# Will this change to a Trainium2 kernel pass its check?

The kernel runs 4 model parts in a row (lintf, samvit, mingru, tinystar) on the 8 cores of one Trainium2 chip. It is written with Tile and Bass and kept as a source tree under src/, which a build step joins into one file. The check builds it, runs it in the instruction-level simulator with the race detector on, and compares the outputs with a reference. The source before the change passes.

## The change

~~~diff
--- a/src/common/arena.py
+++ b/src/common/arena.py
@@ -2,7 +2,7 @@
 from src.common.isa import BF16, F32
 STAGES = ("l_attend", "l_mlp", "s_attend", "s_mlp", "m_scan", "m_gates", "m_mlp", "t_attend", "t_mlp", "t_sum")
 SIZES = {
-    "const": 19968,
+    "const": 22016,
     "w1": 49152,
     "w2": 61440,
     "w3": 11264,
--- a/src/lintf/mlp.py
+++ b/src/lintf/mlp.py
@@ -49,14 +49,13 @@
     pace(p, 2, 3, t("l.xn"), h2)
     p.dve.after(here)
     return [product(p, slot, there[slot]) for slot in range(2)]
-def send(p, slot, side, part):
+def share(p, slot, side, part):
     t, bank = p.t, p.bank[PARTS[slot]]
     own = 1 - side if slot == 0 else side
     residual = t("l.x1z")[:, bass.ds(own, 1), :].rearrange("p a n -> p (a n)")
     bank.free = p.dve.after(part, p.residual, p.empty).tensor_tensor(t("l.q")[:, slot, :], bank.ap, residual, ALU.add)
-    (sent,) = exchange.swap(p, (f"q{slot}", t("l.qfar")[:, slot, :], t("l.q")[:, slot, :], bank.free))
-    return sent, [sent.there, bank.free]
-def output(p, slot, ready):
+    return f"q{slot}", t("l.qfar")[:, slot, :], t("l.q")[:, slot, :], bank.free
+def output(p, slot, swapped):
     t, s = p.t, slice(slot, slot + 1)
-    return p.dve.after(ready).tensor_tensor(t("l.y")[:, s, :], t("l.q")[:, s, :], t("l.qfar")[:, s, :], ALU.add)
+    return p.dve.after(swapped.there, swapped.ready).tensor_tensor(t("l.y")[:, s, :], t("l.q")[:, s, :], t("l.qfar")[:, s, :], ALU.add)
 
--- a/src/lintf/plan.py
+++ b/src/lintf/plan.py
@@ -1,6 +1,6 @@
 from src.common.arena import pack
 from src.common.isa import BF16, F32
-A, M, SAMVIT = "l_attend", "l_mlp", "s_mlp"
+A, M, SAMVIT, LAST = "l_attend", "l_mlp", "s_mlp", "m_mlp"
 PLAN = [
     *pack("const", 1024, (A, M), [
         ("l.wide_a", (2, 512), BF16),
@@ -18,10 +18,8 @@
         ("l.up", (128, 4, 1024), BF16),
         ("l.down", (128, 8, 512), BF16),
     ]),
-    *pack("w1", 32768, (M, SAMVIT), [
-        ("l.q", (128, 2, 512), BF16),
-        ("l.y", (128, 2, 512), BF16),
-    ]),
+    *pack("w1", 32768, (M, SAMVIT), [("l.q", (128, 2, 512), BF16)]),
+    *pack("const", 19968, (M, LAST), [("l.y", (128, 2, 512), BF16)]),
     *pack("w1", 36864, (A, M), [("l.x1z", (128, 2, 512), F32)]),
     *pack("act", 0, (A, M), [
         ("l.x", (128, 512), BF16),
--- a/src/samvit/mlp.py
+++ b/src/samvit/mlp.py
@@ -40,13 +40,12 @@
     xh = p.dve.after(xn).tensor_scalar(t("s.xh"), row, 0.5, None, ALU.mult)
     p.bank[2 * RESIDUAL].free = p.bank[2 * RESIDUAL + 1].free = xh
     return marks, xh
-def stage(p, heads, gap):
+def stage(p, heads):
     t = p.t
     p.stream.unpark("m.vec", "t.vec")
     x1 = projected(p, heads)
     spin(p, 4, 3)
     h2, xh = norm(p, x1)
-    gap()
     hid = up_gelu(p, t("s.hid"), t("s.h2T"), t("s.up"), t("s.cols"), C.BIAS_UP, (1, 7, 0), h2, [p.stream.mark("s.up0", "s.up1", "s.up2")] * 3, units=hidden(12), order=ORDER)
     roots(p)
     sent = []
--- a/src/schedule.py
+++ b/src/schedule.py
@@ -56,27 +56,24 @@
             parts = l_mlp.stage(p, l_mix.stage(p, k, q, states), lambda: s_attend.ahead(p), lambda: s_attend.prepare(p))
             norm.roots(p)
             p.dve.after(states.here)
-            rows, ready = l_mlp.send(p, 0, side, parts[0])
+            (rows,) = exchange.swap(p, l_mlp.share(p, 0, side, parts[0]))
             p.stream.through("s.up1", after=rows.ready)
-            late = lambda: rest.extend(l_mlp.send(p, 1, side, parts[1]))
             rest = []
-            qk = s_attend.stage(p, l_mlp.output(p, 0, ready), late)
+            qk = s_attend.stage(p, l_mlp.output(p, 0, rows), lambda: rest.append(l_mlp.share(p, 1, side, parts[1])))
             folds = m_windows.prepare(p)
             mT = s_scores.stage(p, qk)
-            (heads,) = exchange.swap(p, ("heads", t("s.other"), t("s.mT").rearrange("p j r -> p (j r)"), mT))
+            heads, others = exchange.swap(p, ("heads", t("s.other"), t("s.mT").rearrange("p j r -> p (j r)"), mT), rest[0])
             p.stream.through("m.wy", after=heads.ready)
             s_mlp.early(p, mT)
-            own = lambda rank: t("l.y")[:, 1 - rank // 4, :]
-            first_out = [(slots.by_rank(p.gathered["y0"]), own)]
-            other_work = lambda: rest.append(exchange.to_first(p, "y0", first_out, l_mlp.output(p, 1, rest[1])))
             p.dve.after(heads.here)
-            halves, tails = s_mlp.stage(p, heads, other_work)
+            halves, tails = s_mlp.stage(p, heads)
             p.stream.through("t.kn1", after=halves.ready)
             ready = m_windows.ahead(p)
             piece = m_windows.stage(p, folds, ready, halves.there)
             p.act.engine.preload_act_table(FN.Silu)
             pieces = exchange.gather(p, "pieces", t("m.pieces"), t("m.piece").rearrange("p k r -> p (k r)"), piece)
-            p.stream.through("m.wo1", after=[pieces.here, rows.here, rest[0].here, rest[2]])
+            p.stream.through("m.wo1", after=[pieces.here, rows.here, others.here])
+            y0 = l_mlp.output(p, 1, others)
             y1 = m_windows.rows(p, tails.there)
             t_query.ahead(p)
             p.dve.after(p.stream.mark("t.vec")).tensor_scalar(t("t.eighth"), t("t.rows")[0:2, :], 0.125, None, ALU.mult)
@@ -86,6 +83,8 @@
             norm.roots(p)
             trail = exchange.scatter(p, "trail", t("m.gT"), t("m.g"), g)
             p.stream.through("t.down", after=trail.ready)
+            own = lambda rank: t("l.y")[:, 1 - rank // 4, :]
+            exchange.to_first(p, "y0", [(slots.by_rank(p.gathered["y0"]), own)], y0)
             m_mlp.early(p, y1)
             t_keys.turn(p, range(5, 12), (3, 4, 5, 6))
             warm.spin(p, 1, 1)
~~~

## Review

The diff moves the q1 swap beside heads, the l.y tile to const 19968, and the y0 send behind the trail scatter in src/schedule.py. This look asks in which order src/schedule.py issues the stages, the exchanges and the stream calls around these hunks.

~~~text
$ cat -n src/schedule.py | sed -n '24,103p'
24	from src.tinystar import mlp as t_mlp
25	from src.tinystar import plan as t_plan
26	from src.tinystar import query as t_query
27	from src.tinystar import total as t_total
28	PLAN = [*consts.PLAN, *slots.PLAN, *l_plan.PLAN, *s_plan.PLAN, *m_plan.PLAN, *t_plan.PLAN]
29	def fill(p, core):
30	    s_small, s_weights = s_loads.batches(p, core)
31	    m_small, gates, m_wo, m_mlp_weights = m_loads.batches(p)
32	    t_small, keys, values, t_first, t_late = t_loads.batches(p, core)
33	    for small in (s_small, m_small, t_small):
34	        p.stream.park(small)
35	    for batches in (s_weights, gates, keys, m_wo, m_mlp_weights, t_first, values, t_late):
36	        p.stream.add(batches)
37	def run(tc, ins, outs):
38	    with ExitStack() as stack, tc.manual_schedule():
39	        p = Program(tc, ins, outs, PLAN, stack)
40	        t, nc = p.t, p.nc
41	        p.stream.add(l_loads.batches(p))
42	        side = nc.vector.snap(nc.vector.partition_id() // 4)
43	        p.gathered = slots.gathered(p)
44	        with p.section("stack"):
45	            p.stream.through("l.rows2")
46	            core = nc.sync.partition_id()
47	            fill(p, core)
48	            norm.roots(p)
49	            consts.make(p)
50	            nc.gpsimd.remote_dma_hostgen_rebase()
51	            k, mine = l_attend.stage(p)
52	            q, states = l_mix.summed(p, mine)
53	            s_attend.empty(p)
54	            p.stream.unpark("s.vec", "s.rows")
55	            p.stream.through("l.down1", after=states.ready)
56	            parts = l_mlp.stage(p, l_mix.stage(p, k, q, states), lambda: s_attend.ahead(p), lambda: s_attend.prepare(p))
57	            norm.roots(p)
58	            p.dve.after(states.here)
59	            rows, ready = l_mlp.send(p, 0, side, parts[0])
60	            p.stream.through("s.up1", after=rows.ready)
61	            late = lambda: rest.extend(l_mlp.send(p, 1, side, parts[1]))
62	            rest = []
63	            qk = s_attend.stage(p, l_mlp.output(p, 0, ready), late)
64	            folds = m_windows.prepare(p)
65	            mT = s_scores.stage(p, qk)
66	            (heads,) = exchange.swap(p, ("heads", t("s.other"), t("s.mT").rearrange("p j r -> p (j r)"), mT))
67	            p.stream.through("m.wy", after=heads.ready)
68	            s_mlp.early(p, mT)
69	            own = lambda rank: t("l.y")[:, 1 - rank // 4, :]
70	            first_out = [(slots.by_rank(p.gathered["y0"]), own)]
71	            other_work = lambda: rest.append(exchange.to_first(p, "y0", first_out, l_mlp.output(p, 1, rest[1])))
72	            p.dve.after(heads.here)
73	            halves, tails = s_mlp.stage(p, heads, other_work)
74	            p.stream.through("t.kn1", after=halves.ready)
75	            ready = m_windows.ahead(p)
76	            piece = m_windows.stage(p, folds, ready, halves.there)
77	            p.act.engine.preload_act_table(FN.Silu)
78	            pieces = exchange.gather(p, "pieces", t("m.pieces"), t("m.piece").rearrange("p k r -> p (k r)"), piece)
79	            p.stream.through("m.wo1", after=[pieces.here, rows.here, rest[0].here, rest[2]])
80	            y1 = m_windows.rows(p, tails.there)
81	            t_query.ahead(p)
82	            p.dve.after(p.stream.mark("t.vec")).tensor_scalar(t("t.eighth"), t("t.rows")[0:2, :], 0.125, None, ALU.mult)
83	            t_keys.turn(p, range(0, 5), (4, 5, 6, 7))
84	            warm.spin(p, 1, 2)
85	            g = m_scan.stage(p, pieces, ready)
86	            norm.roots(p)
87	            trail = exchange.scatter(p, "trail", t("m.gT"), t("m.g"), g)
88	            p.stream.through("t.down", after=trail.ready)
89	            m_mlp.early(p, y1)
90	            t_keys.turn(p, range(5, 12), (3, 4, 5, 6))
91	            warm.spin(p, 1, 1)
92	            y2 = m_mlp.stage(p, trail)
93	            t_query.prepare(p, pieces.here)
94	            q, k, hT = t_query.stage(p, y2)
95	            outs = [(slots.by_fours(p.gathered[name]), lambda rank, name=name: t("m." + name)) for name in ("y1", "y2")]
96	            mT = t_attend.stage(p, q, k, hT, lambda: exchange.to_first(p, "y1y2", outs, [y1, m_mlp.output(p)]))
97	            h2 = t_mlp.project(p, mT)
98	            h2s = exchange.gather(p, "h2s", t("t.h2s"), t("t.h2T").rearrange("p k r -> p (k r)"), h2)
99	            for name in ("y1", "y2"):
100	                p.foreign += [(m.sem, m.count, p.gathered[name]) for m in h2s.ready]
101	            t_mlp.rows(p)
102	            warm.spin(p, 6, 2)
103	            part = t_mlp.stage(p, h2s)
~~~

src/schedule.py showed the old y0 work inside s_mlp.stage, before t.kn1 and m.wo1; the new output reads l.q and l.qfar after the m.wo1 call on line 79, whose waits lose rest[2]. This look asks how exchange.swap, scatter and to_first issue transfers and what here, there and ready mean, since the diff calls them.

~~~text
$ cat -n src/common/exchange.py | sed -n '1,80p'
1	from concourse.libnrt import CoreAddress, get_dma_mask_from_physical, logical_to_physical_core_id
2	from concourse.replica_groups import get_cc_xor_peer_info
3	from src.common.isa import GROUP
4	from src.common.lanes import Mark
5	CORES_PER_NODE = 128
6	TO_FIRST = 4 * 16 + 4 * 8
7	class Sent:
8	    def __init__(self, here, there, ready):
9	        self.here, self.there, self.ready = here, there, ready
10	def _semaphores(p, name):
11	    return [p.tc.alloc_semaphore(f"{name}_{end}", fresh=True) for end in ("in", "out")]
12	def _track(p, arrived, n, dst, sent, m, src, ready):
13	    p.foreign += [(arrived, n, dst), (sent, m, src)]
14	    return Sent(Mark(sent, m), Mark(arrived, n), flat(ready))
15	def flat(marks):
16	    if isinstance(marks, (list, tuple)):
17	        return [m for part in marks for m in flat(part)]
18	    return [] if marks is None else [marks]
19	def _broadcast(p, name, dst, src, ready, **how):
20	    arrived, sent = _semaphores(p, name)
21	    pool, last = p.nc.gpsimd, flat(ready)
22	    p.pool.after(last[:-1])
23	    if not p.entered:
24	        how["bir_kernel_barrier"], p.entered = GROUP, True
25	    trigger = pool.remote_dma_broadcast_einops(dst, src, remote_sem=arrived, local_sem=sent, **how)
26	    if last:
27	        trigger.wait_op(last[-1].sem, last[-1].count, "sem-ge")
28	    return _track(p, arrived, trigger.ins.remote_sem_inc(), dst, sent, pool.remote_dma_broadcast_local_sem_inc, src, ready)
29	def gather(p, name, every, mine, ready, pattern="R p f -> S p R f"):
30	    return _broadcast(p, name, every, mine, ready, repeat=pattern)
31	def scatter(p, name, out, mine, ready, pattern="R p S f -> S p R f", **sizes):
32	    return _broadcast(p, name, out, mine, ready, rearrange=pattern, sizes=sizes or None)
33	def swap(p, *sends):
34	    ends = [_semaphores(p, name) for name, *_ in sends]
35	    pool = p.nc.gpsimd
36	    for arm in pool.switch_core_id(n=CORES_PER_NODE):
37	        peer = get_cc_xor_peer_info(arm.logical, 4)
38	        for (arrived, sent), (_, theirs, mine, ready) in zip(ends, sends):
39	            for m in flat(ready):
40	                pool.wait_ge(m.sem, m.count)
41	            pool.remote_dma(theirs, mine, remote_sem=arrived, local_sem=sent, pid=peer.peer_pid, routing_id=peer.peer_routing_id, dma_engine_mask=peer.peer_dma_mask)
42	    n = bin(peer.peer_dma_mask).count("1")
43	    return [_track(p, arrived, n, theirs, sent, n, mine, ready) for (arrived, sent), (_, theirs, mine, ready) in zip(ends, sends)]
44	def share(p, name, slots, mine, ready):
45	    ends = [_semaphores(p, f"{name}{k}") for k in range(2)]
46	    pool, sent = p.nc.gpsimd, ends[0][1]
47	    for arm in pool.switch_core_id(n=CORES_PER_NODE):
48	        peer, self_ = get_cc_xor_peer_info(arm.logical, 4), CoreAddress.from_physical(logical_to_physical_core_id(arm.logical))
49	        slot = 1 - arm.logical % 8 // 4
50	        for m in flat(ready):
51	            pool.wait_ge(m.sem, m.count)
52	        for pid, rid, mask in ((peer.peer_pid, peer.peer_routing_id, peer.peer_dma_mask), (self_.pnc, self_.rid, 0xFFFF & ~peer.peer_dma_mask)):
53	            pool.remote_dma(slots[slot], mine, remote_sem=ends[slot][0], local_sem=sent, pid=pid, routing_id=rid, dma_engine_mask=mask)
54	    n = bin(peer.peer_dma_mask).count("1")
55	    p.foreign += [(ends[k][0], n, slots[k]) for k in range(2)] + [(sent, 16, mine)]
56	    return [Mark(end[0], n) for end in ends], Mark(sent, 16)
57	def to_first(p, name, pieces, ready):
58	    arrived, sent = _semaphores(p, name)
59	    pool = p.nc.gpsimd
60	    for arm in pool.switch_core_id(n=CORES_PER_NODE):
61	        rank = arm.logical % 8
62	        here, there = (logical_to_physical_core_id(k) for k in (arm.logical, arm.logical - rank))
63	        first, mask = CoreAddress.from_physical(there), get_dma_mask_from_physical(here, there)
64	        for m in flat(ready):
65	            pool.wait_ge(m.sem, m.count)
66	        for gathered, mine in pieces:
67	            pool.remote_dma(gathered[rank], mine(rank), remote_sem=arrived, local_sem=sent, pid=first.pnc, routing_id=first.rid, dma_engine_mask=mask)
68	        own = len(pieces) * bin(mask).count("1")
69	        if rank:
70	            pool.nop().then_inc(arrived, len(pieces) * TO_FIRST)
71	        if own < len(pieces) * 16:
72	            pool.nop().then_inc(sent, len(pieces) * 16 - own)
73	    for gathered, mine in pieces:
74	        p.foreign += [(arrived, len(pieces) * TO_FIRST, gathered), (sent, len(pieces) * 16, mine(0))]
75	    return Mark(sent, len(pieces) * 16)
~~~

The diff moves l.y to const and leaves l.q at w1 32768, so the neighbours in both arenas decide whether the bytes are shared. This look asks which pack lines in src place tiles in const or w1, and at which offsets and stages.

~~~text
$ grep -rnE 'pack\("(const|w1)"|"const"|def pack|SIZES|qfar' src
src/tinystar/plan.py:5:    *pack("const", 4608, ("s_attend", S), [
src/tinystar/plan.py:11:    *pack("const", 15616, (FIRST, S), [
src/tinystar/plan.py:22:    *pack("w1", 36864, ("m_scan", A), [
src/samvit/plan.py:5:    *pack("const", 7360, (FIRST, M), [
src/common/slots.py:7:    ("l.qfar", (128, 2, 512), BF16),
src/common/slots.py:15:]) + pack("const", 5504, ("l_attend", "t_sum"), [("t.all", (96, 8, 96), BF16)])
src/common/arena.py:4:SIZES = {
src/common/arena.py:5:    "const": 19968,
src/common/arena.py:14:for _name, _size in SIZES.items():
src/common/arena.py:15:    START[_name] = sum(SIZES[k] for k in START)
src/common/arena.py:16:TOTAL = sum(SIZES.values())
src/common/arena.py:18:def pack(region, start, span, items):
src/common/arena.py:26:    assert at <= SIZES[region], f"{region}: {at} bytes packed, {SIZES[region]} in the region"
src/common/consts.py:5:PLAN = pack("const", 0, (FIRST, LAST), [
src/mingru/plan.py:5:    *pack("const", 1024, ("s_attend", M), [
src/mingru/plan.py:19:    *pack("w1", 0, ("m_scan", M), [
src/lintf/mlp.py:57:    (sent,) = exchange.swap(p, (f"q{slot}", t("l.qfar")[:, slot, :], t("l.q")[:, slot, :], bank.free))
src/lintf/mlp.py:61:    return p.dve.after(ready).tensor_tensor(t("l.y")[:, s, :], t("l.q")[:, s, :], t("l.qfar")[:, s, :], ALU.add)
src/lintf/plan.py:5:    *pack("const", 1024, (A, M), [
src/lintf/plan.py:13:    *pack("w1", 0, (A, M), [
src/lintf/plan.py:21:    *pack("w1", 32768, (M, SAMVIT), [
src/lintf/plan.py:25:    *pack("w1", 36864, (A, M), [("l.x1z", (128, 2, 512), F32)]),
~~~

The greps listed w1 packs in src/mingru/plan.py line 19 from m_scan and src/tinystar/plan.py line 22; exchange.py line 75 showed to_first returning the sent mark, line 43 swap returning each Sent. This look asks which w1 tiles of mingru cover l.q's bytes from 32768 to 34816 at m_scan.

~~~text
$ cat -n src/mingru/plan.py | sed -n '1,60p'
1	from src.common.arena import pack
2	from src.common.isa import BF16, F32
3	FIRST, A, G, M, T = "l_attend", "m_scan", "m_gates", "m_mlp", "t_attend"
4	PLAN = [
5	    *pack("const", 1024, ("s_attend", M), [
6	        ("m.tall", (6, 128), BF16),
7	        ("m.wide", (1, 512), BF16),
8	        ("m.rows", (1, 512), BF16),
9	        ("m.cols", (128, 15), F32),
10	        ("m.fold", (128, 64), BF16),
11	        ("m.order", (64, 40), BF16),
12	    ]),
13	    *pack("w3", 0, (FIRST, M), [
14	        ("m.wy", (128, 4, 128), BF16),
15	        ("m.wu", (128, 4, 128), BF16),
16	        ("m.wf", (128, 4, 128), BF16),
17	        ("m.wo", (128, 8, 512), BF16),
18	    ]),
19	    *pack("w1", 0, ("m_scan", M), [
20	        ("m.gate", (128, 4, 1536), BF16),
21	        ("m.up", (128, 4, 1536), BF16),
22	        ("m.down", (128, 12, 512), BF16),
23	    ]),
24	    *pack("act", 0, (A, T), [("m.y1", (64, 768), BF16)]),
25	    *pack("act", 2048, (A, M), [
26	        ("m.xq", (128, 4, 40), BF16),
27	        ("m.sq", (128, 4, 40), BF16),
28	        ("m.xg", (128, 4, 40), F32),
29	        ("m.root", (128, 40), F32),
30	        ("m.piece", (128, 4, 40), BF16),
31	    ]),
32	    *pack("act", 5120, (A, M), [
33	        ("m.th", (128, 320), F32),
34	        ("m.keep", (128, 320), F32),
35	        ("m.feed", (128, 320), F32),
36	        ("m.trail", (128, 320), F32),
37	        ("m.side", (128, 320), F32),
38	        ("m.g", (128, 8, 40), BF16),
39	    ]),
40	    *pack("act", 12288, (A, T), [
41	        ("m.sg", (128, 12, 40), F32),
42	        ("m.hid", (128, 12, 40), BF16),
43	        ("m.h2T", (128, 4, 40), BF16),
44	        ("m.yT", (128, 4, 40), BF16),
45	        ("m.y2", (40, 512), BF16),
46	    ]),
47	]
~~~

The greps showed the const size in src/common/arena.py line 5, the totals on line 16 and an assertion on line 26. This look asks what spans mean in pack, whether arena.py bounds TOTAL against the memory of a partition, and how regions start.

~~~text
$ cat -n src/common/arena.py | sed -n '1,60p'
1	from concourse import mybir
2	from src.common.isa import BF16, F32
3	STAGES = ("l_attend", "l_mlp", "s_attend", "s_mlp", "m_scan", "m_gates", "m_mlp", "t_attend", "t_mlp", "t_sum")
4	SIZES = {
5	    "const": 19968,
6	    "w1": 49152,
7	    "w2": 61440,
8	    "w3": 11264,
9	    "w4": 27648,
10	    "recv": 13632,
11	    "act": 22528,
12	}
13	START = {}
14	for _name, _size in SIZES.items():
15	    START[_name] = sum(SIZES[k] for k in START)
16	TOTAL = sum(SIZES.values())
17	WIDTH = {BF16: 2, F32: 4}
18	def pack(region, start, span, items):
19	    out, at = [], start
20	    for name, shape, dtype in items:
21	        free = WIDTH[dtype]
22	        for n in shape[1:]:
23	            free *= n
24	        out.append((name, START[region] + at, free, shape, dtype, (STAGES.index(span[0]), STAGES.index(span[1]))))
25	        at += (free + 31) // 32 * 32
26	    assert at <= SIZES[region], f"{region}: {at} bytes packed, {SIZES[region]} in the region"
27	    return out
28	def check(plan):
29	    assert len({p[0] for p in plan}) == len(plan), "two tensors of one name"
30	    for i, (a, at, n, _, _, span) in enumerate(plan):
31	        for b, bt, m, _, _, other in plan[:i]:
32	            if at < bt + m and bt < at + n and span[0] <= other[1] and other[0] <= span[1]:
33	                raise AssertionError(f"{a} and {b} share bytes in one stage")
34	class Arena:
35	    def __init__(self, tc, plan, stack):
36	        check(plan)
37	        nc = self.nc = tc.nc
38	        base = (nc.sbuf_base + 63) // 64 * 64
39	        pad = base - nc.sbuf_base
40	        stack.enter_context(nc.sbuf_tensor("arena", [128, TOTAL + pad], mybir.dt.uint8))
41	        self.plan = {p[0]: p for p in plan}
42	        self.base, self.placed = base, {}
43	        self.pairs = [stack.enter_context(nc.psum_tensor(f"pair{i}", [128, 2, 512], F32)) for i in range(4)]
44	    def ap(self, name):
45	        if name not in self.placed:
46	            _, at, _, shape, dtype, _ = self.plan[name]
47	            self.placed[name] = self.nc.alloc_sbuf_tensor_at(name, list(shape), dtype, offset=self.base + at)
48	        t = self.placed[name]
49	        return t[tuple(slice(None) for _ in shape_of(t))]
50	def shape_of(t):
51	    return t.shape
~~~

schedule.py line 79 passes marks as after to p.stream.through, and the diff removes rest[2] from them. This look asks what through does with after, on which queue or engine the loads go, and whether anything else orders a load after readers of the bytes it overwrites.

~~~text
$ cat -n src/common/stream.py | sed -n '1,70p'
1	from src.common.isa import F32
2	from src.common.lanes import Mark
3	RING = 32
4	IN_FLIGHT = 4_000_000
5	class Batch:
6	    def __init__(self, name, loads, queue="sync"):
7	        self.name, self.loads, self.queue = name, loads, queue
8	class Stream:
9	    def __init__(self, program):
10	        self.nc = program.nc
11	        self.ring = [program.tc.alloc_semaphore(f"load{i}") for i in range(RING)]
12	        self.order, self.issued, self.parked = [], 0, {}
13	        self.begin()
14	    def begin(self):
15	        self.count, self.live, self.done, self.flying = [0] * RING, {}, [], []
16	    def add(self, batches):
17	        self.order += batches
18	    def through(self, name, after=None):
19	        self.hold(after)
20	        while True:
21	            batch = self.order.pop(0)
22	            self.issue(batch)
23	            if batch.name == name:
24	                return
25	    def park(self, batches):
26	        self.parked |= {b.name: b for b in batches}
27	    def unpark(self, *names):
28	        for name in names:
29	            self.issue(self.parked.pop(name))
30	    def hold(self, marks):
31	        for mark in marks if isinstance(marks, list) else [marks]:
32	            if mark is not None:
33	                self.nc.sync.wait_ge(mark.sem, mark.count)
34	    def issue(self, batch):
35	        self.live[batch.name] = self.load(batch.loads, getattr(self.nc, batch.queue))
36	    def load(self, loads, engine):
37	        slot = self.issued % RING
38	        self.issued += 1
39	        if self.count[slot]:
40	            engine.wait_ge(self.ring[slot], self.count[slot])
41	        self.count[slot] += 16 * len(loads)
42	        mark = Mark(self.ring[slot], self.count[slot])
43	        if engine is self.nc.sync:
44	            self.make_room(sum(size_of(dst) for dst, _ in loads), mark)
45	        for dst, src in loads:
46	            engine.dma_start(out=dst, in_=src).then_inc(self.ring[slot], 16)
47	        self.done += [(mark, dst) for dst, _ in loads]
48	        return mark
49	    def make_room(self, size, mark):
50	        while self.flying and sum(n for n, _ in self.flying) + size > IN_FLIGHT:
51	            _, oldest = self.flying.pop(0)
52	            self.nc.sync.wait_ge(oldest.sem, oldest.count)
53	        self.flying.append((size, mark))
54	    def mark(self, *names):
55	        return [self.live.get(n) for n in names]
56	    def finish(self, done):
57	        for mark, ap in self.done:
58	            t = ap.tensor
59	            done.setdefault((mark.sem, mark.count), []).append(t[tuple(slice(None) for _ in t.shape)])
60	def size_of(ap):
61	    n = 4 if ap.dtype == F32 else 2
62	    for k in ap.shape:
63	        n *= k
64	    return n
~~~

mingru/plan.py puts m.down at 24576 to 36864 in w1, over l.q at 32768 to 34816; stream.py line 33 makes sync wait on after; arena.py bounds regions but not TOTAL. This look asks in which batch, before or after m.wo1, src/mingru/loads.py fills m.gate, m.up and m.down.

~~~text
$ cat -n src/mingru/loads.py | sed -n '1,60p'
1	from src.common.stream import Batch
2	from src.common.vectors import pieces, plain, tall_loads, tiled, wide_loads
3	def batches(p):
4	    i, t = (lambda n: p.ins["mingru_" + n]), p.t
5	    w = lambda name, src: Batch("m." + name, [(t("m." + name), tiled(i(src)))])
6	    def deep(name, src, tiles, step):
7	        return [Batch(f"m.{name}{k // step}", pieces(t("m." + name), plain(i(src)), k, k + step, 2)) for k in range(0, tiles, step)]
8	    vec = tall_loads([i("b_u"), i("b_f"), i("g_m")], t("m.tall")) + wide_loads([i("g_a")], t("m.wide")) + wide_loads([i("b_o")], t("m.rows"))
9	    gates = [w("wf", "w_f"), w("wu", "w_u"), w("wy", "w_y")]
10	    return [Batch("m.vec", vec, "scalar")], gates, deep("wo", "w_o", 8, 4), deep("gate", "w_mgate", 4, 2) + deep("up", "w_mup", 4, 2) + deep("down", "w_mdown", 12, 4)
~~~

schedule.py line 88 passes trail.ready as after for the loads up to t.down, which exchange.py line 28 makes from g, the mark that m_scan.stage returns on line 85. This look asks which engine produces g in src/mingru/scan.py and so whether g implies the output read of l.q.

~~~text
$ cat -n src/mingru/scan.py | sed -n '1,60p'
1	from src.common.isa import ALU, FN
2	from src.common.mm import chain
3	from src.mingru import config as C
4	def stage(p, pieces, columns_ready):
5	    t, cols = p.t, p.t("m.cols")
6	    f, u, y = (p.bank[b].ap[:, 0 : C.LENGTH] for b in (4, 5, 6))
7	    x = t("m.pieces").rearrange("p r (k m j) -> p k m r j", k=4, j=4)
8	    over = lambda w: [(w[:, k, :], x[:, k, :, :, :]) for k in range(4)]
9	    mf, mu, my = chain(p, f, over(t("m.wf")), [pieces.there, p.stream.mark("m.wf", "m.wu", "m.wy"), [p.bank[b].free for b in (4, 5, 6)]]), chain(p, u, over(t("m.wu"))), chain(p, y, over(t("m.wy")))
10	    th, keep, feed, trail, side = (t("m." + n) for n in ("th", "keep", "feed", "trail", "side"))
11	    a = p.act.after(mf, columns_ready).activation(th, f, FN.Tanh, bias=cols[:, C.SHIFTED : C.SHIFTED + 1], scale=0.5)
12	    k = p.act.after(a).activation(keep, th, FN.Identity, bias=p.t("eps")[:, 2:3], scale=0.5)
13	    b = p.dve.after(a).tensor_scalar(feed, th, -0.5, 0.5, ALU.mult, ALU.add)
14	    d = p.dve.after(mu, b).scalar_tensor_tensor(feed, u, cols[:, C.BIAS_U : C.BIAS_U + 1], feed, ALU.add, ALU.mult)
15	    s = p.act.after(my).activation(side, y, FN.Silu)
16	    p.bank[4].free, p.bank[5].free, p.bank[6].free = a, d, s
17	    d = p.dve.after(k, d).tensor_tensor_scan(trail, keep, feed, 0.0, ALU.mult, ALU.add)
18	    split = lambda x, first, n: x[:, first : first + 8 * n].rearrange("p (m s j) -> p s m j", s=8, j=4)
19	    for dst, first, n in ((slice(0, C.CRIT), 8 * C.REST, C.CRIT), (slice(C.CRIT, C.ROWS), 0, C.REST)):
20	        out = t("m.g")[:, :, dst].rearrange("p s (m j) -> p s m j", j=4)
21	        m = p.dve.after(d, s).tensor_tensor(out, split(trail, first, n), split(side, first, n), ALU.mult)
22	    return m
~~~

The grep put l.qfar in src/common/slots.py line 7, and the new output reads it later than the old one did, after the pieces gather on schedule.py line 78. This look asks which other received tiles share the bytes of l.qfar and how gathered y0 is placed.

~~~text
$ cat -n src/common/slots.py | sed -n '1,50p'
1	from src.common.arena import pack
2	from src.common.isa import BF16
3	PLAN = pack("recv", 0, ("l_attend", "t_sum"), [
4	    ("l.shares", (128, 260), BF16),
5	    ("l.state", (128, 4, 65), BF16),
6	    ("l.h2s", (128, 2, 512), BF16),
7	    ("l.qfar", (128, 2, 512), BF16),
8	    ("s.other", (128, 384), BF16),
9	    ("s.halves0", (128, 512), BF16),
10	    ("s.halves1", (128, 256), BF16),
11	    ("m.pieces", (128, 8, 160), BF16),
12	    ("m.gT", (128, 8, 40), BF16),
13	    ("t.h2s", (128, 8, 72), BF16),
14	    ("t.shares", (96, 8, 96), BF16),
15	]) + pack("const", 5504, ("l_attend", "t_sum"), [("t.all", (96, 8, 96), BF16)])
16	OUTPUTS = {"y0": (1024, 512), "y1": (512, 768), "y2": (320, 512)}
17	def gathered(p):
18	    return {n: p.nc.dram_tensor("gathered_" + n, list(s), BF16)[:, :] for n, s in OUTPUTS.items()}
19	def by_rank(gathered):
20	    return gathered.rearrange("(r p) f -> r p f", r=8)
21	def by_fours(gathered):
22	    return gathered.rearrange("(m r j) f -> r m j f", r=8, j=4)
~~~

loads.py line 10 and schedule.py line 35 put gate, up and down after m.wo1, scan.py line 21 makes g on p.dve, and slots.py packs l.qfar apart from its neighbours. rest[2] was the wait on y0's sent semaphore. This look asks where src waits for gathered y0, foreign marks and the end of the kernel.

~~~text
$ grep -rnE 'foreign|gathered|finish|wait_ge|sem_clear|late\(|l\.q"|l\.y"|alloc_semaphore|drain|barrier' src
src/samvit/mlp.py:15:    t, x = p.t, p.t("l.y")[:, 0, :]
src/samvit/attend.py:35:    x = t("l.y")[:, 0:1, :]
src/schedule.py:43:        p.gathered = slots.gathered(p)
src/schedule.py:69:            own = lambda rank: t("l.y")[:, 1 - rank // 4, :]
src/schedule.py:70:            first_out = [(slots.by_rank(p.gathered["y0"]), own)]
src/schedule.py:95:            outs = [(slots.by_fours(p.gathered[name]), lambda rank, name=name: t("m." + name)) for name in ("y1", "y2")]
src/schedule.py:100:                p.foreign += [(m.sem, m.count, p.gathered[name]) for m in h2s.ready]
src/schedule.py:107:            outputs.copy(p, p.outs[0], p.gathered["y0"], 8)
src/schedule.py:108:            outputs.copy(p, p.outs[1], p.gathered["y1"], 4)
src/schedule.py:110:            outputs.copy(p, p.outs[2][m_config.LENGTH - n :, :], p.gathered["y2"][:n, :], 3)
src/schedule.py:111:            outputs.copy(p, p.outs[2][: m_config.LENGTH - n, :], p.gathered["y2"][n:, :], 7)
src/common/slots.py:17:def gathered(p):
src/common/slots.py:18:    return {n: p.nc.dram_tensor("gathered_" + n, list(s), BF16)[:, :] for n, s in OUTPUTS.items()}
src/common/slots.py:19:def by_rank(gathered):
src/common/slots.py:20:    return gathered.rearrange("(r p) f -> r p f", r=8)
src/common/slots.py:21:def by_fours(gathered):
src/common/slots.py:22:    return gathered.rearrange("(m r j) f -> r m j f", r=8, j=4)
src/common/outputs.py:1:def copy(p, out, gathered, run):
src/common/outputs.py:3:    p.nc.sync.dma_start(out=long(out), in_=long(gathered))
src/common/stream.py:11:        self.ring = [program.tc.alloc_semaphore(f"load{i}") for i in range(RING)]
src/common/stream.py:33:                self.nc.sync.wait_ge(mark.sem, mark.count)
src/common/stream.py:40:            engine.wait_ge(self.ring[slot], self.count[slot])
src/common/stream.py:52:            self.nc.sync.wait_ge(oldest.sem, oldest.count)
src/common/stream.py:56:    def finish(self, done):
src/common/lanes.py:22:                self.engine.wait_ge(m.sem, m.count)
src/common/exchange.py:11:    return [p.tc.alloc_semaphore(f"{name}_{end}", fresh=True) for end in ("in", "out")]
src/common/exchange.py:13:    p.foreign += [(arrived, n, dst), (sent, m, src)]
src/common/exchange.py:24:        how["bir_kernel_barrier"], p.entered = GROUP, True
src/common/exchange.py:40:                pool.wait_ge(m.sem, m.count)
src/common/exchange.py:51:            pool.wait_ge(m.sem, m.count)
src/common/exchange.py:55:    p.foreign += [(ends[k][0], n, slots[k]) for k in range(2)] + [(sent, 16, mine)]
src/common/exchange.py:65:            pool.wait_ge(m.sem, m.count)
src/common/exchange.py:66:        for gathered, mine in pieces:
src/common/exchange.py:67:            pool.remote_dma(gathered[rank], mine(rank), remote_sem=arrived, local_sem=sent, pid=first.pnc, routing_id=first.rid, dma_engine_mask=mask)
src/common/exchange.py:73:    for gathered, mine in pieces:
src/common/exchange.py:74:        p.foreign += [(arrived, len(pieces) * TO_FIRST, gathered), (sent, len(pieces) * 16, mine(0))]
src/common/program.py:15:        self.lanes = {k: Lane(k, e, tc.alloc_semaphore("lane_" + k)) for k, e in engines.items()}
src/common/program.py:34:            self.foreign = []
src/common/program.py:36:            self.stream.finish(done)
src/common/program.py:37:            for sem, count, ap in self.foreign:
(45 lines in all)
~~~

arena.py line 16 sums the regions, and the const growth of 2048 bytes (22016 minus 19968) widens the arena tensor that line 40 allocates. This look asks which lib lines give the capacity of an SBUF partition and its base for Trainium2.

~~~text
$ grep -rnE '(sbuf|SBUF|state_buf).*(= *[0-9]|1024|capacity|usable)|sbuf_base|sbuf_top|[Oo]ut of (SBUF|memory)' lib/concourse
(library or docs, not printed)
~~~

The lib grep pointed to isa_rust.pyi line 40 and bass_core_rust.pyi line 1026, stubs that name a usable end but give no number; src showed y0 copied on schedule.py line 107, its wait not shown. This look asks whether docs state the usable bytes of an SBUF partition.

~~~text
$ grep -rnE '(SBUF|sbuf|partition).*([0-9] ?Ki?B|[0-9] ?Mi?B|1966|2129|2[01][0-9],?[0-9]{3})|usable_end|([0-9] ?Ki?B|bytes).*per partition' docs
(library or docs, not printed)
~~~

The docs grep pointed to memories/01-sbuf.md line 22, which gives about 208 KiB usable per partition; the enlarged arena of 207680 bytes is below 212992, though the exact base was not read. The wait ahead of the y0 copy and Lane internals stay unread. This call asks whether the changed kernel passes.

## Verdict

1. The change computes y0 after m.wo1, sends it after trail, swaps q1 with heads, and moves l.y to const 19968.
2. Main hazard: m.down starts at w1 24576, so its rows of 1024 bytes numbered 8 and 9 cover l.q at 32768 to 34816 (src/mingru/plan.py 19-23). Formerly sync waited on rest[2], y0 sent. Now loads.py line 10 and schedule.py 35 put m.down after m.wo1, in the t.down call, which waits on g. scan.py 21 makes g on p.dve, issued after y0's DVE read, so g likely implies that read. Both l.q sends are covered by rows.here and others.here, held on sync (stream.py 33). Closed, save that Lane was not read.
3. Received data: slots.py packs l.qfar beside its neighbours with no overlap, so the later read stays valid.
4. l.y ends at 19968 + 2048 = 22016, the new size; the old size bounded the other const packs (arena.py 26), so a late send reads intact bytes.
5. Capacity: 205632 + 2048 = 207680, under about 212992; exact base open, weighed low.
6. Pool queue: q1's mark comes from a DVE instruction issued before mT; y0's precedes g. No cycle appears.
7. Semaphores are fresh per exchange with unchanged counts. The wait before the y0 copy on line 107 was not read: open, weighed low.
The l.q overwrite weighs most and likely stays ordered.

Forecast: passes.

## The check

~~~text
tile_stack_lintf_samvit_mingru_tinystar.py: 46 modules, 1729 lines
Relative error of output 0 in the simulator: 3.418e-03
Relative error of output 1 in the simulator: 4.466e-03
Relative error of output 2 in the simulator: 5.445e-03
Relative error of output 3 in the simulator: 6.453e-03
1 passed
~~~

## What the pass rests on

The check printed 1 passed with errors up to 6.453e-03, so the l.q overwrite stayed ordered, as far as the check can tell. Lane internals stayed unread, and what g's mark stands for depends on them. This look asks how src/common/lanes.py increments and counts a lane's semaphore.

~~~text
$ cat -n src/common/lanes.py | sed -n '1,60p'
1	EPOCH = [0]
2	class Mark:
3	    def __init__(self, sem, count):
4	        self.sem, self.count, self.epoch = sem, count, EPOCH[0]
5	class Quiet:
6	    def __init__(self, lane):
7	        self.lane = lane
8	    def __getattr__(self, op):
9	        return lambda *args, **how: self.lane.issue(op, False, args, how)
10	class Lane:
11	    def __init__(self, name, engine, sem):
12	        self.name, self.engine, self.sem = name, engine, sem
13	        self.quiet = Quiet(self)
14	        self.begin()
15	    def begin(self):
16	        self.count, self.covered, self.seen, self.touched = 0, True, {}, {}
17	    def after(self, *marks):
18	        for m in marks:
19	            if isinstance(m, (list, tuple)):
20	                self.after(*m)
21	            elif m is not None and m.epoch == EPOCH[0] and self.seen.get(id(m.sem), 0) < m.count:
22	                self.engine.wait_ge(m.sem, m.count)
23	                self.seen[id(m.sem)] = m.count
24	        return self
25	    def issue(self, op, marked, args, how):
26	        for a in (*args, *how.values()):
27	            tensor = getattr(a, "tensor", None)
28	            if tensor is not None and tensor.name not in self.touched:
29	                self.touched[tensor.name] = a
30	        inst = getattr(self.engine, op)(*args, **how)
31	        self.covered = marked
32	        if not marked:
33	            return None
34	        inst.then_inc(self.sem, 1)
35	        self.count += 1
36	        return Mark(self.sem, self.count)
37	    def __getattr__(self, op):
38	        return lambda *args, **how: self.issue(op, True, args, how)
~~~

The passing check used the race detector, whose notion of order decides whether a y0 read that m.down does not wait for is reported although it likely runs in time. This look asks what the docs say about the race detector and its ordering rules.

~~~text
$ grep -rnE '[Rr]ace detector|RaceCondition|vector clock|happens.before' docs
(library or docs, not printed)
~~~

The grep in src/common/program.py showed foreign marks handled at lines 34 to 37, with the lanes at line 15. This look asks how section ends wait for foreign marks and whether anything there would order a DVE read of l.q with the later load of m.down.

~~~text
$ cat -n src/common/program.py | sed -n '1,60p'
1	from contextlib import contextmanager
2	from src.common.arena import Arena
3	from src.common.lanes import EPOCH, Lane
4	from src.common.stream import Stream
5	class Bank:
6	    def __init__(self, ap):
7	        self.ap, self.free = ap, None
8	class Program:
9	    def __init__(self, tc, ins, outs, plan, stack):
10	        self.tc, self.nc = tc, tc.nc
11	        nc = tc.nc
12	        self.ins = {k: v[tuple(slice(None) for _ in v.shape)] for k, v in ins.items()}
13	        self.outs = [v[:, :] for v in outs]
14	        engines = dict(pe=nc.tensor, act=nc.scalar, dve=nc.vector, pool=nc.gpsimd)
15	        self.lanes = {k: Lane(k, e, tc.alloc_semaphore("lane_" + k)) for k, e in engines.items()}
16	        self.pe, self.act, self.dve, self.pool = (self.lanes[k] for k in engines)
17	        self.arena = Arena(tc, plan, stack)
18	        self.pairs = self.arena.pairs
19	        self.bank = [Bank(self.pairs[i // 2][:, i % 2, :]) for i in range(8)]
20	        self.stream = Stream(self)
21	        self.entered = False
22	    def t(self, name):
23	        return self.arena.ap(name)
24	    @contextmanager
25	    def section(self, name):
26	        done = {}
27	        EPOCH[0] += 1
28	        with self.tc.tile_critical(name=name, done=done):
29	            for lane in self.lanes.values():
30	                lane.begin()
31	            for bank in self.bank:
32	                bank.free = None
33	            self.stream.begin()
34	            self.foreign = []
35	            yield
36	            self.stream.finish(done)
37	            for sem, count, ap in self.foreign:
38	                done.setdefault((sem, count), []).append(whole(ap))
39	            for lane in self.lanes.values():
40	                assert lane.covered, f"{name}: the last instructions of {lane.name} raise nothing"
41	                if lane.count:
42	                    done.setdefault((lane.sem, lane.count), []).extend(whole(a) for a in lane.touched.values())
43	def whole(ap):
44	    t = ap.tensor
45	    return t[tuple(slice(None) for _ in t.shape)]
~~~

lanes.py lines 34 to 36 showed each marked DVE instruction raising the lane semaphore by one, so g's count includes the y0 read; program.py lines 36 to 42 hand completions to the section's end. This patch asks whether issuing y0 behind the loads that wait on g leaves the l.q read unordered with m.down.

Safety rests on y0's DVE read of l.q preceding m_scan.stage on the same lane: the count in g then includes that read, and sync waits for g before it loads m.down over w1 32768 to 34816. The patch issues the same y0 instruction after the t.down call. The wait on g then says nothing about the read of l.q, and the m.down load, on another queue, has no order with it. The race detector should report a RaceCondition between the read and the load, although the values would likely be right in time.

~~~diff
--- a/src/schedule.py
+++ b/src/schedule.py
@@ -73,7 +73,6 @@
             p.act.engine.preload_act_table(FN.Silu)
             pieces = exchange.gather(p, "pieces", t("m.pieces"), t("m.piece").rearrange("p k r -> p (k r)"), piece)
             p.stream.through("m.wo1", after=[pieces.here, rows.here, others.here])
-            y0 = l_mlp.output(p, 1, others)
             y1 = m_windows.rows(p, tails.there)
             t_query.ahead(p)
             p.dve.after(p.stream.mark("t.vec")).tensor_scalar(t("t.eighth"), t("t.rows")[0:2, :], 0.125, None, ALU.mult)
@@ -83,6 +82,7 @@
             norm.roots(p)
             trail = exchange.scatter(p, "trail", t("m.gT"), t("m.g"), g)
             p.stream.through("t.down", after=trail.ready)
+            y0 = l_mlp.output(p, 1, others)
             own = lambda rank: t("l.y")[:, 1 - rank // 4, :]
             exchange.to_first(p, "y0", [(slots.by_rank(p.gathered["y0"]), own)], y0)
             m_mlp.early(p, y1)
~~~

The build succeeds, and the run is stopped by the race detector with RaceCondition between the vector engine's read of l.q and the sync load of m.down.

~~~text
tile_stack_lintf_samvit_mingru_tinystar.py: 46 modules, 1729 lines
E   concourse.bass_interp.WorkerRaceCondition: Worker process crashed during simulation: 1 (exit code 1), 2 (exit code 1), 3 (exit code 1), 4 (exit code 1), 5 (exit code 1), 6 (exit code 1), 7 (exit code 1), 8 (exit code 1)
E   Worker 1 raised bass_rust.RaceCondition: Single-core race (core 0)
E   WRITE(timed_kernel/m.down_149) without proper synchronization with prior op READ(timed_kernel/l.q_1253) which is DVE instruction #70, but this WRITE is only synchronized with DVE instructions through #69. The current op is SDMA packets on HWDGE queue of SP (qSPDynamicHW) engines 0,1,2,3,4,5,6,7,8,9,10,11,12,13,14,15 (#71 on engine 0).
E   Prior Instruction I-2997 : DVE TensorTensor wait:S[q1_in]>=8 out=[dt.bfloat16@timed_kernel/l.y_1667_set+512:[[1024, 128], [1, 512]]] in=[dt.bfloat16@timed_kernel/l.q_1253_set+512:[[1024, 128], [1, 512]], dt.bfloat16@timed_kernel/l.qfar_1255_set+512:[[1024, 128], [1, 512]]] op=AluOpType.add  update:S[lane_dve]++1 layer=timed_kernel
E   Current Instruction I-2956 :  SP DMACopy wait:S[load12]>=32 out=[dt.bfloat16@timed_kernel/m.down_149_set+4096:[[6144, 128], [512, 2], [1, 512]]] in=[dt.bfloat16@mingru_w_mdown_set+524288:[[512, 128], [65536, 2], [1, 512]]] queue=qSPDynamicHW mode=Copy oob_is_err=True cce_op=AluOpType.bypass single_packet=False ant_dge_precooked=True  update:S[load12]+=16 layer=timed_kernel
E   Prior READ AP: PhysicalAccessPattern(ap=[[1024, 128], [1, 512]], offset=512, dtype=dt.bfloat16, dynamic_ap_info=None, memref='timed_kernel/l.q_1253', memsetref='timed_kernel/l.q_1253_set', shape_register=None, bass_ap=None)
E   Current WRITE AP: PhysicalAccessPattern(ap=[[6144, 128], [512, 2], [1, 512]], offset=4096, dtype=dt.bfloat16, dynamic_ap_info=None, memref='timed_kernel/m.down_149', memsetref='timed_kernel/m.down_149_set', shape_register=None, bass_ap=None)
E   Shadow view of prior READ:497
E   Shadow view of current WRITE:1013
E   Prior Instruction Traceback:
E     File "test_sim_stack_lintf_samvit_mingru_tinystar.py", line 1161, in test_tile_stack_lintf_samvit_mingru_tinystar
E       _rtest()
E     File "test_sim_stack_lintf_samvit_mingru_tinystar.py", line 867, in test_tile_stack_lintf_samvit_mingru_tinystar
E       _ret = tile_stack_lintf_samvit_mingru_tinystar_kernel(tc, ins, outs)
E     File "src/main.py:16, in tile_stack_lintf_samvit_mingru_tinystar_kernel
E       schedule__run(tc, ins, outs)
E     File "src/schedule.py:85, in schedule__run
E       y0 = lintf_mlp__output(p, 1, others)
E     File "src/lintf/mlp.py:60, in lintf_mlp__output
E       return p.dve.after(swapped.there, swapped.ready).tensor_tensor(t("l.y")[:, s, :], t("l.q")[:, s, :], t("l.qfar")[:, s, :], common_isa__ALU.add)
E     File "src/common/lanes.py:38, in <lambda>
E       return lambda *args, **how: self.issue(op, True, args, how)
E     File "src/common/lanes.py:30, in issue
E       inst = getattr(self.engine, op)(*args, **how)
E   Current Instruction Traceback:
E     File "test_sim_stack_lintf_samvit_mingru_tinystar.py", line 1161, in test_tile_stack_lintf_samvit_mingru_tinystar
E       _rtest()
E     File "test_sim_stack_lintf_samvit_mingru_tinystar.py", line 867, in test_tile_stack_lintf_samvit_mingru_tinystar
E       _ret = tile_stack_lintf_samvit_mingru_tinystar_kernel(tc, ins, outs)
E     File "src/main.py:16, in tile_stack_lintf_samvit_mingru_tinystar_kernel
E       schedule__run(tc, ins, outs)
E     File "src/schedule.py:84, in schedule__run
E       p.stream.through("t.down", after=trail.ready)
E     File "src/common/stream.py:22, in through
E       self.issue(batch)
E     File "src/common/stream.py:35, in issue
E       self.live[batch.name] = self.load(batch.loads, getattr(self.nc, batch.queue))
E     File "src/common/stream.py:46, in load
E       engine.dma_start(out=dst, in_=src).then_inc(self.ring[slot], 16)
E   caused by RuntimeError: in instruction I-2956: OpDebugInfo(OpDebugInfoData { op_name: None, tensorizer_id: None, filename: Some("tile_stack_lintf_samvit_mingru_tinystar.py"), lineno: Some(149), bass_funcname: Some("common_stream__Stream.load"), kernel_name: Some("test_tile_stack_lintf_samvit_mingru_tinystar:timed_kernel"), 
E   (The other workers' errors are in this exception's `raised`, and on stderr.)
1 failed
~~~

## Why

In src/mingru/plan.py, m.down covers the w1 bytes of l.q, which the deferred y0 addition reads on DVE. The change issues that addition before m_scan.stage; src/mingru/scan.py then makes g on the same lane, and sync waits for g before the t.down call in src/schedule.py loads m.down. The changed kernel passed. With the addition issued after the t.down call and the wait on g kept, the run raised RaceCondition: m.down's write was only synchronized with DVE through #69, while l.q's read was #70. The runs do not isolate the moved l.y, the joint swap or the later send.

In both passing versions, l.q's last DVE read was issued before the DVE instruction whose mark gates m.down's load; in the failing version it was issued after it.

Read before the verdict: src/schedule.py:24-103, src/common/exchange.py:1-80, src/mingru/plan.py:1-60, src/common/arena.py:1-60, src/common/stream.py:1-70, src/mingru/loads.py:1-60, src/mingru/scan.py:1-60, src/common/slots.py:1-50.
